# Will this change to a Trainium2 kernel pass its check?

The kernel runs 4 model parts in a row (moonenc, mixerb, ret350, qwenmoe) on the 8 cores of one Trainium2 chip. It is written with Tile and Bass and kept as a source tree under src/, which a build step joins into one file. The check builds it, runs it in the instruction-level simulator with the race detector on, and compares the outputs with a reference. The source before the change passes.

## The change

~~~diff
--- a/src/qwenmoe/attention.py
+++ b/src/qwenmoe/attention.py
@@ -1,44 +1,72 @@
 from src.common import vectors
 from src.common.base import ACT, ALU, AX, BF16, F32
 from src.qwenmoe.config import HEADS, TOKENS
-BLOCKS = ((0, 0), (1, 0), (1, 1))
-def scores(k, h):
-    nc, qT, kT = k.nc, k.buf("qw.qT"), k.buf("qw.kT")
-    rows = slice(64 * h, 64 * (h + 1))
-    ps = k.bank(3 + h, (128, 2, TOKENS), F32)
-    for j in range(2):
-        n, own = 128 * (j + 1), slice(128 * j, 128 * (j + 1))
+TURNS = ((0, 0), (1, 0), (1, 1))
+TILES = [(h, j) for h in range(HEADS) for j in range(2)]
+NAMES = ("scored", "topped", "lit", "scaled", "turned", "copied0", "copied1", "mixed", "out")
+class Attention:
+    def __init__(self, k):
+        self.k, self.nc = k, k.nc
+        self.qT, self.kT, self.v, self.top, self.sum, self.p, self.pT, self.mixT = (k.buf("qw." + n) for n in ("qT", "kT", "v", "max", "sum", "p", "pT", "mixT"))
+        self.ident, self.mask = k.buf("ident"), k.buf("qw.mask")
+        self.scores = [k.bank(b, (128, TOKENS), F32) for b in (2, 3, 4, 7)]
+        self.flat, self.out = ([k.bank(b + h, s, d) for h in range(HEADS)] for b, s, d in ((5, (128, 3, 128), BF16), (0, (128, TOKENS), F32)))
+        self.sem = {n: k.signal("qwen_" + n) for n in NAMES}
+    def done(self):
+        lists = {
+            ("scored", 4): [self.qT, self.kT, self.mask],
+            ("topped", 4): self.scores,
+            ("lit", 4): [*self.scores, self.top],
+            ("scaled", 4): [self.p, self.sum],
+            ("turned", 2): [self.p, self.ident],
+            ("copied0", 1): [self.flat[0], self.pT],
+            ("copied1", 1): [self.flat[1], self.pT],
+            ("mixed", 2): [self.v, self.pT],
+            ("out", 2): [*self.out, self.mixT, self.k.buf("columns")],
+        }
+        return {(self.sem[n], count): [t[:] for t in tiles] for (n, count), tiles in lists.items()}
+    def score(self, i, h, j):
+        nc, ps, n, own = self.nc, self.scores[i], 128 * (j + 1), slice(128 * j, 128 * (j + 1))
+        rows = slice(64 * h, 64 * (h + 1))
         for s in range(2):
-            nc.tensor.matmul(ps[:, j, 0:n], lhsT=qT[rows, s, own], rhs=kT[rows, s, 0:n], start=s == 0, stop=False, skip_group_check=True)
-        nc.tensor.matmul(ps[:, j, own], lhsT=k.buf("ident")[:], rhs=k.buf("qw.mask")[:], start=False, stop=True, skip_group_check=True)
-        nc.vector.tensor_reduce(k.buf("qw.max")[:, h, j : j + 1], ps[:, j, 0:n], axis=AX.X, op=ALU.max, negate=True)
-    return ps
-def weights(k, h, ps):
-    nc, p, total = k.nc, k.buf("qw.p"), k.buf("qw.sum")
-    for j in range(2):
-        n = 128 * (j + 1)
-        nc.scalar.activation(p[:, h, j, 0:n], ps[:, j, 0:n], ACT.Exp, bias=k.buf("qw.max")[:, h, j : j + 1], accum_out=total[:, h, j : j + 1])
-    nc.vector.reciprocal(total[:, h, :], total[:, h, :])
-    for j in range(2):
-        n = 128 * (j + 1)
-        nc.vector.tensor_scalar(p[:, h, j, 0:n], p[:, h, j, 0:n], total[:, h, j : j + 1], None, op0=ALU.mult)
-def mixed(k, h):
-    nc, p, pT, v = k.nc, k.buf("qw.p"), k.buf("qw.pT"), k.buf("qw.v")
-    ps = k.bank(5 + h, (128, 3, 128), BF16)
-    for b, (j, i) in enumerate(BLOCKS):
-        nc.tensor.transpose(ps[:, b, :], p[:, h, j, 128 * i : 128 * (i + 1)], k.buf("ident")[:])
-    nc.vector.tensor_copy(pT[:, h], ps[:])
-    out = k.bank(h, (128, TOKENS), F32)
-    cols = slice(128 * h, 128 * (h + 1))
-    nc.tensor.matmul(out[:], lhsT=v[:, 0, cols], rhs=pT[:, h, 0:2].rearrange("p b t -> p (b t)"), start=True, stop=False, skip_group_check=True)
-    nc.tensor.matmul(out[:, 128:], lhsT=v[:, 1, cols], rhs=pT[:, h, 2], start=False, stop=True, skip_group_check=True)
-    nc.scalar.activation(k.buf("qw.mixT")[:, h], out[:], ACT.Identity, bias=vectors.columns(k, "qwenmoe_b_v")[:, h : h + 1])
+            nc.tensor.matmul(ps[:, 0:n], lhsT=self.qT[rows, s, own], rhs=self.kT[rows, s, 0:n], start=s == 0, stop=False, skip_group_check=True)
+        nc.tensor.matmul(ps[:, own], lhsT=self.ident[:], rhs=self.mask[:], start=False, stop=True, skip_group_check=True).then_inc(self.sem["scored"], 1)
+        nc.vector.wait_ge(self.sem["scored"], i + 1)
+        nc.vector.tensor_reduce(self.top[:, h, j : j + 1], ps[:, 0:n], axis=AX.X, op=ALU.max, negate=True).then_inc(self.sem["topped"], 1)
+        nc.scalar.wait_ge(self.sem["topped"], i + 1)
+        nc.scalar.activation(self.p[:, h, j, 0:n], ps[:, 0:n], ACT.Exp, bias=self.top[:, h, j : j + 1], accum_out=self.sum[:, h, j : j + 1]).then_inc(self.sem["lit"], 1)
+    def scale(self, h):
+        nc = self.nc
+        nc.vector.wait_ge(self.sem["lit"], 2 * (h + 1))
+        nc.vector.reciprocal(self.sum[:, h, :], self.sum[:, h, :])
+        for j in range(2):
+            p = self.p[:, h, j, 0 : 128 * (j + 1)]
+            nc.vector.tensor_scalar(p, p, self.sum[:, h, j : j + 1], None, op0=ALU.mult).then_inc(self.sem["scaled"], 1)
+    def turn(self, h):
+        nc = self.nc
+        nc.tensor.wait_ge(self.sem["scaled"], 2 * (h + 1))
+        for b, (j, i) in enumerate(TURNS):
+            last = nc.tensor.transpose(self.flat[h][:, b, :], self.p[:, h, j, 128 * i : 128 * (i + 1)], self.ident[:])
+        last.then_inc(self.sem["turned"], 1)
+        engine, copy = ((nc.scalar, nc.scalar.copy), (nc.vector, nc.vector.tensor_copy))[h]
+        engine.wait_ge(self.sem["turned"], h + 1)
+        copy(self.pT[:, h], self.flat[h][:]).then_inc(self.sem[f"copied{h}"], 1)
+    def mix(self, h):
+        nc, out, cols = self.nc, self.out[h], slice(128 * h, 128 * (h + 1))
+        nc.tensor.wait_ge(self.sem[f"copied{h}"], 1)
+        nc.tensor.matmul(out[:], lhsT=self.v[:, 0, cols], rhs=self.pT[:, h, 0:2].rearrange("p b t -> p (b t)"), start=True, stop=False, skip_group_check=True)
+        nc.tensor.matmul(out[:, 128:], lhsT=self.v[:, 1, cols], rhs=self.pT[:, h, 2], start=False, stop=True, skip_group_check=True).then_inc(self.sem["mixed"], 1)
+        nc.scalar.wait_ge(self.sem["mixed"], h + 1)
+        bias = vectors.columns(self.k, "qwenmoe_b_v")[:, h : h + 1]
+        nc.scalar.activation(self.mixT[:, h], out[:], ACT.Identity, bias=bias).then_inc(self.sem["out"], 1)
 def emit(k):
-    ps = [scores(k, h) for h in range(HEADS)]
-    for h in range(HEADS):
-        weights(k, h, ps[h])
-    for h in range(HEADS):
-        mixed(k, h)
+    a = Attention(k)
+    with k.tc.tile_critical(name="qwen_attention", done=a.done()):
+        for i, (h, j) in enumerate(TILES):
+            a.score(i, h, j)
+        for step in (a.scale, a.turn, a.mix):
+            for h in range(HEADS):
+                step(h)
     flat = lambda n: k.buf(n)[:].rearrange("p h t -> p (h t)")
     k.exchange.gather(k.buf("qw.mixall")[:].rearrange("p r h t -> p r (h t)"), flat("qw.mixT"), "R p f -> S p R f")
 
--- a/src/ret350/retention.py
+++ b/src/ret350/retention.py
@@ -1,28 +1,39 @@
 from src.common.base import ALU, F32
 from src.common.kernel import LOG_EXP
-from src.common.matmul import accumulate
 from src.ret350.config import BLOCKS, HALF, KSCALE, TOKENS
+ORDER = (2, 3, 0, 1)
+OUT = ((2, ORDER[:2]), (3, ORDER[:2]), (0, ORDER), (1, ORDER))
+NAMES = ("fed", "faded", "mixed", "measured", "copied")
+def halves(t):
+    return t.rearrange("p (m u h) -> p u m h", u=2, h=2)
 def emit(k):
     nc = k.nc
-    qT, kT, v, pT, mix, stats = (k.buf("rt." + n) for n in ("qT", "kT", "v", "pT", "mix", "stats"))
-    parts = lambda t: t.rearrange("p (m u h) -> p u m h", u=2, h=2)
-    for u in (2, 3, 0, 1):
-        ps, fade = k.bank(u, (128, TOKENS), F32), k.buf("rt.fade")[:, u % 2, :]
-        own = slice(u, None, BLOCKS)
-        if u >= 2:
-            accumulate(nc, ps[:], [(kT[:, s, own], qT[:, s, :]) for s in range(2)])
-            nc.vector.scalar_tensor_tensor(pT[:, u, :], ps[:], KSCALE, fade, op0=ALU.mult, op1=ALU.mult)
-        else:
-            half = ps[:, 0 : TOKENS // 2]
-            accumulate(nc, half, [(kT[:, s, own], parts(qT[:, s, :])[:, 0]) for s in range(2)])
-            nc.vector.scalar_tensor_tensor(parts(pT[:, u, :])[:, 0], half.rearrange("p (m h) -> p m h", h=2), KSCALE, parts(fade)[:, 1], op0=ALU.mult, op1=ALU.mult)
+    qT, kT, v, pT, mix, stats, fade = (k.buf("rt." + n) for n in ("qT", "kT", "v", "pT", "mix", "stats", "fade"))
+    scores = {u: k.bank(u, (128, TOKENS), F32) for u in ORDER}
+    out = [k.bank(4 + u, (128, HALF), F32) for u in range(BLOCKS)]
+    fed, faded, mixed, measured, copied = (k.signal("ret_" + n) for n in NAMES)
+    done = {(fed, BLOCKS): [qT, kT], (faded, BLOCKS): [fade, *scores.values()], (mixed, BLOCKS): [pT, v], (measured, BLOCKS): [stats, *out], (copied, BLOCKS): [mix, *out]}
+    with k.tc.tile_critical(name="retention", done={key: [t[:] for t in tiles] for key, tiles in done.items()}):
+        for i, u in enumerate(ORDER):
+            for s in range(2):
+                q = qT[:, s, :] if u >= 2 else halves(qT[:, s, :])[:, 0]
+                ps = scores[u][:] if u >= 2 else scores[u][:, 0 : TOKENS // 2]
+                last = nc.tensor.matmul(ps, lhsT=kT[:, s, u::BLOCKS], rhs=q, start=s == 0, stop=s == 1)
+            last.then_inc(fed, 1)
+            nc.vector.wait_ge(fed, i + 1)
+            table = fade[:, u % 2, :]
+            args = (pT[:, u, :], ps, table) if u >= 2 else (halves(pT[:, u, :])[:, 0], ps.rearrange("p (m h) -> p m h", h=2), halves(table)[:, 1])
+            nc.vector.scalar_tensor_tensor(args[0], args[1], KSCALE, args[2], op0=ALU.mult, op1=ALU.mult).then_inc(faded, 1)
+        for i, (block, seen) in enumerate(OUT):
+            nc.tensor.wait_ge(faded, len(seen))
+            for n, u in enumerate(seen):
+                last = nc.tensor.matmul(out[block][:], lhsT=pT[:, u, block::BLOCKS], rhs=v[:, u, :], start=n == 0, stop=n == len(seen) - 1)
+            last.then_inc(mixed, 1)
+            nc.vector.wait_ge(mixed, i + 1)
+            nc.vector.bn_stats(stats[:, block, :], out[block][:]).then_inc(measured, 1)
+            nc.scalar.wait_ge(measured, i + 1)
+            nc.scalar.copy(mix[:, block, :], out[block][:]).then_inc(copied, 1)
     k.table(LOG_EXP)
-    for b, seen in ((1, (2, 3)), (0, (2, 3, 0, 1))):
-        ps = k.bank(4 + b, (128, 2, HALF), F32)
-        for h in range(2):
-            accumulate(nc, ps[:, h, :], [(pT[:, u, 2 * b + h :: BLOCKS], v[:, u, :]) for u in seen])
-            nc.vector.bn_stats(stats[:, 2 * b + h, :], ps[:, h, :])
-        nc.scalar.copy(mix[:, 2 * b : 2 * b + 2, :], ps[:])
     k.exchange.scatter(k.buf("rt.statsall")[:], stats[:], "R (S a) u c -> S (u a) R c")
     k.exchange.scatter(k.buf("rt.mixall")[:], mix[:], "R (S a) u c -> S (u a) R c")
     k.warm(14, 3)
~~~

## Review

The change moves attention and retention into tile_critical blocks with hand-made semaphores. Where in src/ are tile_critical, signal and bank defined or used, and which other files already use such blocks?

~~~text
$ grep -rnE 'tile_critical|def signal|\.signal\(|def bank|def buf|def table|def warm|alloc_semaphore|\.bank\(' src
src/qwenmoe/start.py:3:def tables(k):
src/qwenmoe/start.py:6:        ps = k.bank(7, (128, 2, 128), BF16)
src/qwenmoe/plan.py:9:def bufs():
src/qwenmoe/attention.py:8:    ps = k.bank(3 + h, (128, 2, TOKENS), F32)
src/qwenmoe/attention.py:27:    ps = k.bank(5 + h, (128, 3, 128), BF16)
src/qwenmoe/attention.py:31:    out = k.bank(h, (128, TOKENS), F32)
src/qwenmoe/out_proj.py:9:        ps = k.bank(2 + u, (128, COLS), F32)
src/qwenmoe/qkv.py:9:        ps = k.bank(j, (128, 2, TOKENS), F32)
src/qwenmoe/qkv.py:22:    ps, cols = k.bank(2, (128, 2, COLS), F32), slice(2 * COLS, 3 * COLS)
src/mixerb/channel_mlp.py:10:    ps = k.bank(4, (128, CC, ROWS), F32)
src/mixerb/plan.py:11:def bufs():
src/mixerb/channel_norm.py:15:    px = k.bank(6, (128, CC, ROWS), F32)
src/mixerb/channel_norm.py:18:    ps = k.bank(7, (128, KC, ROWS), BF16)
src/mixerb/token_mix.py:11:    ps = k.bank(0, (128, TC, PER_CORE), F32)
src/mixerb/token_mix.py:22:        ps = k.bank(1 + g, (ROWS, 4, PER_CORE), F32)
src/ret350/start.py:3:def tables(k):
src/ret350/start.py:6:        ps = k.bank(7 - i, (128, 4, 128), BF16)
src/ret350/mlp.py:17:    ps = k.bank(4, shape, F32)
src/ret350/gate.py:16:        ps = k.bank(4 + h, (128, 4, ROWS), F32)
src/ret350/plan.py:18:def bufs():
src/ret350/out_proj.py:6:    ps = k.bank(0, (128, KC, ROWS), F32)
src/ret350/retention.py:10:        ps, fade = k.bank(u, (128, TOKENS), F32), k.buf("rt.fade")[:, u % 2, :]
src/ret350/retention.py:21:        ps = k.bank(4 + b, (128, 2, HALF), F32)
src/ret350/qkvg.py:9:        banks = [k.bank(2 * j + s, (128, TOKENS), F32) for s in range(2)]
src/ret350/qkvg.py:17:        ps = k.bank(4 + u, (128, 2 * HALF), F32)
src/common/arena.py:53:    def bank(self, first, shape, dtype):
src/common/stream.py:35:        self.ring = [tc.alloc_semaphore(f"stream{i}") for i in range(RING)]
src/common/stream.py:48:        with self.tc.tile_critical(name="load_" + names[0].replace(".", "_"), done={(sem, DMA_INC * len(todo)): [self.arena.get(n)[:] for n in names]}) as section:
src/common/mlp.py:19:    banks = [k.bank(BANKS[g], (128, part.stop - part.start, rows), F32) for g, part in enumerate(parts)]
src/common/mlp.py:20:    fed, summed, lit, over = (k.signal("mlp_" + n) for n in ("fed", "summed", "lit", "over"))
src/common/mlp.py:26:    with k.tc.tile_critical(name="mlp", done=done):
src/common/signals.py:6:            self.known[name] = self.tc.alloc_semaphore(name)
src/common/hand_over.py:4:    ps = k.bank(bank, (rows, chunks, 128), BF16)
src/common/consts.py:4:def bufs(first, last):
src/common/vectors.py:17:def bufs(first, last):
src/common/vectors.py:27:    ps = k.bank(bank, (128, COUNT), BF16)
src/common/norms.py:22:    ps = k.bank(bank, (128, n), F32)
src/common/kernel.py:11:    def buf(self, name):
src/common/kernel.py:13:    def bank(self, first, shape, dtype):
src/common/kernel.py:14:        return self.arena.bank(first, shape, dtype)
(55 lines in all)
~~~

The result points to src/common/arena.py line 53 for bank, src/common/signals.py line 6 for signals and src/common/mlp.py line 26 for an existing critical block. How does bank place its tiles?

~~~text
$ cat -n src/common/arena.py | sed -n '1,80p'
1	from dataclasses import dataclass
2	from src.common.base import PSUM, nbytes
3	SBUF_BYTES = 205 * 1024
4	BANK_BYTES = 2048
5	BANKS = 8
6	ALIGN = 64
7	@dataclass(frozen=True)
8	class Buf:
9	    name: str
10	    shape: tuple
11	    dtype: object
12	    first: str
13	    last: str
14	    @property
15	    def size(self):
16	        n = nbytes(self.dtype)
17	        for d in self.shape[1:]:
18	            n *= d
19	        return -(-n // ALIGN) * ALIGN
20	def solve(bufs, stages):
21	    at = {s: i for i, s in enumerate(stages)}
22	    placed, offsets = [], {}
23	    for b in sorted(bufs, key=lambda b: (-b.size, at[b.first])):
24	        assert b.name not in offsets and at[b.first] <= at[b.last], b
25	        taken = sorted((o, o + p.size) for o, p in placed if at[p.first] <= at[b.last] and at[b.first] <= at[p.last])
26	        offset = 0
27	        for low, high in taken:
28	            if offset + b.size <= low:
29	                break
30	            offset = max(offset, high)
31	        placed.append((offset, b))
32	        offsets[b.name] = offset
33	    return offsets, max(o + p.size for o, p in placed)
34	class Arena:
35	    def __init__(self, tc, stack, bufs, stages):
36	        self.bufs = {b.name: b for b in bufs}
37	        self.stages = stages
38	        self.offsets, self.used = solve(bufs, stages)
39	        assert self.used <= SBUF_BYTES, f"the plan needs {self.used} of {SBUF_BYTES} bytes"
40	        self.sbuf = stack.enter_context(tc.tile_pool(name="arena", bufs=1))
41	        self.psum = stack.enter_context(tc.tile_pool(name="banks", bufs=1, space=PSUM))
42	        self.stage = stages[0]
43	        self.live, self.count = {}, 0
44	    def enter(self, stage):
45	        self.stage = stage
46	    def get(self, name):
47	        b, at = self.bufs[name], self.stages.index
48	        assert at(b.first) <= at(self.stage) <= at(b.last), f"{name} used in {self.stage}, planned {b.first}..{b.last}"
49	        if name not in self.live:
50	            tag = name.replace(".", "_")
51	            self.live[name] = self.sbuf.tile(list(b.shape), b.dtype, name=tag, tag=tag, offset=self.offsets[name])
52	        return self.live[name]
53	    def bank(self, first, shape, dtype):
54	        self.count += 1
55	        tag = f"bank{first}_{self.count}"
56	        return self.psum.tile(list(shape), dtype, name=tag, tag=tag, offset=first * BANK_BYTES)
~~~

The first result also named src/common/mlp.py, lines 19 to 26, where an existing critical block uses hand-made signals. How does that block pair its waits, its increments and its done lists?

~~~text
$ cat -n src/common/mlp.py | sed -n '1,60p'
1	from dataclasses import dataclass
2	from src.common.base import ACT, ALU, F32
3	BANKS = (0, 1, 2, 3)
4	@dataclass
5	class Mlp:
6	    hT: object
7	    up: object
8	    pairs: object
9	    hidT: object
10	    down: object
11	    out: object
12	    groups: list
13	    bias: object = None
14	    wide: object = None
15	def emit(k, m):
16	    nc, (_, chunks, rows) = k.nc, m.hidT.shape
17	    per_bank = 512 // rows
18	    parts = [slice(a, min(a + per_bank, chunks)) for a in range(0, chunks, per_bank)]
19	    banks = [k.bank(BANKS[g], (128, part.stop - part.start, rows), F32) for g, part in enumerate(parts)]
20	    fed, summed, lit, over = (k.signal("mlp_" + n) for n in ("fed", "summed", "lit", "over"))
21	    n = len(parts)
22	    done = {(fed, n): [m.hT[:], m.up[:]], (lit, n): [b[:] for b in banks], (over, 1): [m.hidT[:], m.down[:], m.out[:]]}
23	    if m.bias is not None:
24	        done[(summed, n)] = [k.buf("columns")[:]]
25	        done[(lit, n)].append(m.wide[:])
26	    with k.tc.tile_critical(name="mlp", done=done):
27	        for g, (part, ps) in enumerate(zip(parts, banks)):
28	            for c in range(part.start, part.stop):
29	                last = _group(nc, ps[:, c - part.start, :], m.pairs(c))
30	            last.then_inc(fed, 1)
31	            _light(nc, m, g, part, ps, fed, summed, lit)
32	        ready = 0
33	        for out, operands in m.groups:
34	            for c in range(chunks):
35	                if c // per_bank >= ready:
36	                    ready += 1
37	                    nc.tensor.wait_ge(lit, ready)
38	                lhsT, rhs = operands(c)
39	                last = nc.tensor.matmul(out, lhsT=lhsT, rhs=rhs, start=c == 0, stop=c == chunks - 1, skip_group_check=True)
40	        last.then_inc(over, 1)
41	def _group(nc, out, pairs):
42	    for i, (lhsT, rhs) in enumerate(pairs):
43	        last = nc.tensor.matmul(out, lhsT=lhsT, rhs=rhs, start=i == 0, stop=i == len(pairs) - 1)
44	    return last
45	def _light(nc, m, g, part, ps, fed, summed, lit):
46	    src = ps[:]
47	    if m.bias is None:
48	        nc.scalar.wait_ge(fed, g + 1)
49	    else:
50	        src = m.wide[:, g % 2, 0 : part.stop - part.start, :]
51	        nc.vector.wait_ge(fed, g + 1)
52	        if g >= 2:
53	            nc.vector.wait_ge(lit, g - 1)
54	        nc.vector.tensor_tensor(src, ps[:], m.bias[:, part].unsqueeze(2).to_broadcast(list(ps.shape)), op=ALU.add).then_inc(summed, 1)
55	        nc.scalar.wait_ge(summed, g + 1)
56	    nc.scalar.activation(m.hidT[:, part, :], src, ACT.Gelu_apprx_tanh).then_inc(lit, 1)
57	def transposed(w, hidT, out):
58	    def group(c):
59	        cols = slice(128 * c, 128 * (c + 1))
60	        return out[:, c, :], lambda m: (w[:, m, cols], hidT[:, m, :])
~~~

In arena.py, line 56 places every bank tile at a fixed offset under a fresh tag, so overlap is likely handled by the pool. In mlp.py, lines 22 to 25 build the done lists: hT and up under fed, the banks under lit, hidT, down and out under over, and with a bias also columns under summed and wide under lit. Where does the library define a critical block and its done lists?

~~~text
$ grep -rnE 'tile_critical|\bdone\b|CriticalSection|critical' lib/concourse
(library or docs, not printed)
~~~

The grep pointed to lib/concourse/tile_rust.pyi line 849 for tile_critical and lines 823 to 829 for barriers that give no order in a critical body. What does that signature promise about entry waits, done lists, semaphore values and tile release?

~~~text
$ cat -n lib/concourse/tile_rust.pyi | sed -n '843,922p'
(library or docs, not printed)
~~~

Lines 849 to 855 of the stub showed the parameter list of tile_critical, with nothing on the meaning of done lists, entry waits or release. Which pages in docs/ describe critical blocks, the done argument and same-engine ordering within such a block?

~~~text
$ grep -rnE 'tile_critical|done=|same engine|in-order|pipelin|drain' docs
(library or docs, not printed)
~~~

The grep pointed to docs/trainium-docs/engines/02-vector-engine.md lines 313 to 355, on the Vector drain and on pairs of Vector instructions without a wait. In the change, reciprocal on self.sum precedes tensor_scalar reading the same column with no wait between. When is such a pair a race?

~~~text
$ cat -n docs/trainium-docs/engines/02-vector-engine.md | sed -n '313,380p'
(library or docs, not printed)
~~~

Line 325 reports a trn2 measurement in the default relaxed mode: a tensor_reduce statistic taken as the per-partition scalar of the very next Vector instruction came out stale when no semaphore stood between. It adds that Tile supplies the semaphore for data dependencies and that raw Bass has to write it. Line 333 says that a held instruction starts after all earlier Vector instructions have finished. Do the Tile page's critical-block rules and the race detector treat such a same-engine pair as a race?

~~~text
$ grep -rnE '(same.engine|Critical sections|tile_critical|in a critical|critical section).*(race|wait|order|semaphore|done|enter|release|write)' docs/programming-models/02-tile.md
grep: docs/programming-models/02-tile.md: No such file or directory
~~~

That path did not exist. Lines elsewhere in docs/ should hold the same rules: which lines state how a race detector or a critical block treats two instructions on one engine, and how the done lists act?

~~~text
$ grep -rnE 'race detector.*(engine|order|same)|(same.engine|one engine).*(race|semaphore)|tile_critical.*(done|order|wait|race|body|inside)|`done`|done=\{|critical section.*(wait|order|semaphore)' docs/trainium-docs/programming-models
(library or docs, not printed)
~~~

The grep pointed to docs/trainium-docs/programming-models/02-tile.md lines 118 to 140: between two instructions of a critical body Tile places no wait, also when both are on one engine. What do these lines say of entry waits, of the coverage and exclusivity of done lists, and of the tiles accessed?

~~~text
$ cat -n docs/trainium-docs/programming-models/02-tile.md | sed -n '114,172p'
(library or docs, not printed)
~~~

Lines 118 to 172 showed that with done= Tile orders each body instruction behind what came earlier on its tensors (line 153), that the values count from entry, and that item 2 leaves the order of the body's instructions among themselves to the kernel. Does the simulator's race detector treat two accesses on one engine without a wait as unordered?

~~~text
$ grep -rnE '(race).*(same.engine|one engine|own engine|in.order|pipelin|same queue)|(same.engine|one engine|own engine).*(race|not ordered|unordered|RAW|read.after.write)' lib/concourse
(library or docs, not printed)
~~~

That grep showed no line on the detector's treatment of one engine. The Vector page names the race detector at lines 333, 342 and 354, among others. What do the other docs lines that name it say of two accesses on one engine without a semaphore?

~~~text
$ grep -rnE 'race.detect.*|detect_race.*|same-engine (RAW|read|write|data|depend|hazard).*' docs
(library or docs, not printed)
~~~

The grep showed 04-gpsimd-engine.md line 145, an unwaited pair reported on Pool, and 02-psum.md line 206, bank conflicts between engines; no line seen said outright that the detector reports the Vector case. The open hazards are the reciprocal pair, bank reuse at the entries, signal counts and engine order. Does the run report the unguarded reciprocal pair?

## Verdict

1. The change puts attention and retention into tile_critical blocks with hand-made semaphores and one PSUM bank per score tile or retention output.
2. Before, this was ordinary code, whose data dependencies get semaphores from Tile (02-vector-engine.md line 325). Between two instructions of a body Tile places no wait, also when both are on one engine (02-tile.md line 118; item 2, line 169).
3. Counts: in attention, scored, topped, lit and scaled reach 4, turned, mixed and out 2, each copied signal 1. In retention, each of the five signals reaches 4. These match the done keys, and counts start at entry (line 157). signals.py was seen at one line only, so sharing of these names is likely closed, not proved.
4. Engine order: each wait in the diff stands after its increment in traced order, so no cycle shows inside the bodies.
5. Banks: arena.py line 56 places them; with done=, ordering a body's instructions behind earlier users of their tensors falls to Tile (line 153). How the pool handles overlapping tiles was not read; likely covered.
6. Retention: each output bank goes through mixed, then measured, before the copy; faded guards pT.
7. Main risk: scale(h) issues reciprocal into self.sum[:, h, :] and then tensor_scalar on Vector, which reads self.sum[:, h, j : j + 1] as its scalar. Reciprocal increments nothing and no wait stands between. 02-vector-engine.md line 325 reports stale scalars of this kind for a tensor_reduce statistic, on trn2 in the default relaxed mode; a reciprocal is likely no safer. All operands start in one quadrant, so by the rules of lines 337 to 340 tensor_scalar is not held. The detector's code was not found, but it likely reports this read-after-write.

Forecast: data race.

## The check

~~~text
tile_stack_moonenc_mixerb_ret350_qwenmoe.py: 51 modules, 1415 lines
E   concourse.bass_interp.WorkerRaceCondition: Worker process crashed during simulation: 1 (exit code 1), 2 (exit code 1), 3 (exit code 1), 4 (exit code 1), 5 (exit code 1), 6 (exit code 1), 7 (exit code 1), 8 (exit code 1)
E   Worker 1 raised bass_rust.RaceCondition: Single-core race (core 0)
E   READ(qw_sum_3569) without proper synchronization with prior op WRITE(qw_sum_3569) which is DVE instruction #164, but this READ is only synchronized with DVE instructions through #161.
E   Prior Instruction I-3612 : DVE Reciprocal wait:S[qwen_lit]>=2 out=[dt.float32@qw_sum_3569_set:[[4, 128], [1, 2]]] in=[dt.float32@qw_sum_3569_set:[[4, 128], [1, 2]]]  layer=timed_kernel/qw.attn
E   Current Instruction I-3613 : DVE TensorScalarPtr out=[dt.bfloat16@qw_p_3570_set:[[1024, 128], [1, 128]]] in=[dt.bfloat16@qw_p_3570_set:[[1024, 128], [1, 128]], dt.float32@qw_sum_3569_set:[[4, 128], [1, 1]]] op0=AluOpType.mult reverse0=False op1=AluOpType.bypass reverse1=False apply_transpose=False is_tensor_scalar_addr=False is_scalar_tensor_tensor=False is_tensor_tensor_scan=False negate_second_output=False  update:S[qwen_scaled]++1 layer=timed_kernel/qw.attn
E   Prior WRITE AP: PhysicalAccessPattern(ap=[[4, 128], [1, 2]], offset=0, dtype=dt.float32, dynamic_ap_info=None, memref='qw_sum_3569', memsetref='qw_sum_3569_set', shape_register=None, bass_ap=None)
E   Current READ AP: PhysicalAccessPattern(ap=[[4, 128], [1, 1]], offset=0, dtype=dt.float32, dynamic_ap_info=None, memref='qw_sum_3569', memsetref='qw_sum_3569_set', shape_register=None, bass_ap=None)
E   Shadow view of prior WRITE:2122
E   Shadow view of current READ:2115
E   Prior Instruction Traceback:
E     File "test_sim_stack_moonenc_mixerb_ret350_qwenmoe.py", line 1161, in test_tile_stack_moonenc_mixerb_ret350_qwenmoe
E       _rtest()
E     File "test_sim_stack_moonenc_mixerb_ret350_qwenmoe.py", line 867, in test_tile_stack_moonenc_mixerb_ret350_qwenmoe
E       _ret = tile_stack_moonenc_mixerb_ret350_qwenmoe_kernel(tc, ins, outs)
E     File "src/main.py:8, in tile_stack_moonenc_mixerb_ret350_qwenmoe_kernel
E       schedule__run(tc, stack, {name: whole(t) for name, t in ins.items()}, [whole(t) for t in outs])
E     File "src/schedule.py:86, in schedule__run
E       step()
E     File "src/schedule.py:73, in <lambda>
E       out["qw.attn"] = [lambda: store(0, 0, 5), lambda: store(1, 0, 5), lambda: store(2, 128, 4), lambda: qwenmoe_attention__emit(k)]
E     File "src/qwenmoe/attention.py:69, in qwenmoe_attention__emit
E       step(h)
E     File "src/qwenmoe/attention.py:41, in scale
E       nc.vector.reciprocal(self.sum[:, h, :], self.sum[:, h, :])
E   Current Instruction Traceback:
E     File "test_sim_stack_moonenc_mixerb_ret350_qwenmoe.py", line 1161, in test_tile_stack_moonenc_mixerb_ret350_qwenmoe
E       _rtest()
E     File "test_sim_stack_moonenc_mixerb_ret350_qwenmoe.py", line 867, in test_tile_stack_moonenc_mixerb_ret350_qwenmoe
E       _ret = tile_stack_moonenc_mixerb_ret350_qwenmoe_kernel(tc, ins, outs)
E     File "src/main.py:8, in tile_stack_moonenc_mixerb_ret350_qwenmoe_kernel
E       schedule__run(tc, stack, {name: whole(t) for name, t in ins.items()}, [whole(t) for t in outs])
E     File "src/schedule.py:86, in schedule__run
E       step()
E     File "src/schedule.py:73, in <lambda>
E       out["qw.attn"] = [lambda: store(0, 0, 5), lambda: store(1, 0, 5), lambda: store(2, 128, 4), lambda: qwenmoe_attention__emit(k)]
E     File "src/qwenmoe/attention.py:69, in qwenmoe_attention__emit
E       step(h)
E     File "src/qwenmoe/attention.py:44, in scale
E       nc.vector.tensor_scalar(p, p, self.sum[:, h, j : j + 1], None, op0=common_base__ALU.mult).then_inc(self.sem["scaled"], 1)
E   caused by RuntimeError: in instruction I-3613: OpDebugInfo(OpDebugInfoData { op_name: None, tensorizer_id: None, filename: Some("tile_stack_moonenc_mixerb_ret350_qwenmoe.py"), lineno: Some(913), bass_funcname: Some("qwenmoe_attention__Attention.scale"), kernel_name: Some("test_tile_stack_moonenc_mixerb_ret350_qwenmoe:timed_kernel/qw.attn"), 
E   (The other workers' errors are in this exception's `raised`, and on stderr.)
1 failed
~~~

## Finding the cause

The run answered yes: the detector named the READ of qw_sum by I-3613 after the WRITE by I-3612, from lines 44 and 41 of src/qwenmoe/attention.py. Which exact lines hold NAMES, the done lists and scale, and does anything else there read a result on its own engine without a wait?

~~~text
$ cat -n src/qwenmoe/attention.py | sed -n '1,72p'
1	from src.common import vectors
2	from src.common.base import ACT, ALU, AX, BF16, F32
3	from src.qwenmoe.config import HEADS, TOKENS
4	TURNS = ((0, 0), (1, 0), (1, 1))
5	TILES = [(h, j) for h in range(HEADS) for j in range(2)]
6	NAMES = ("scored", "topped", "lit", "scaled", "turned", "copied0", "copied1", "mixed", "out")
7	class Attention:
8	    def __init__(self, k):
9	        self.k, self.nc = k, k.nc
10	        self.qT, self.kT, self.v, self.top, self.sum, self.p, self.pT, self.mixT = (k.buf("qw." + n) for n in ("qT", "kT", "v", "max", "sum", "p", "pT", "mixT"))
11	        self.ident, self.mask = k.buf("ident"), k.buf("qw.mask")
12	        self.scores = [k.bank(b, (128, TOKENS), F32) for b in (2, 3, 4, 7)]
13	        self.flat, self.out = ([k.bank(b + h, s, d) for h in range(HEADS)] for b, s, d in ((5, (128, 3, 128), BF16), (0, (128, TOKENS), F32)))
14	        self.sem = {n: k.signal("qwen_" + n) for n in NAMES}
15	    def done(self):
16	        lists = {
17	            ("scored", 4): [self.qT, self.kT, self.mask],
18	            ("topped", 4): self.scores,
19	            ("lit", 4): [*self.scores, self.top],
20	            ("scaled", 4): [self.p, self.sum],
21	            ("turned", 2): [self.p, self.ident],
22	            ("copied0", 1): [self.flat[0], self.pT],
23	            ("copied1", 1): [self.flat[1], self.pT],
24	            ("mixed", 2): [self.v, self.pT],
25	            ("out", 2): [*self.out, self.mixT, self.k.buf("columns")],
26	        }
27	        return {(self.sem[n], count): [t[:] for t in tiles] for (n, count), tiles in lists.items()}
28	    def score(self, i, h, j):
29	        nc, ps, n, own = self.nc, self.scores[i], 128 * (j + 1), slice(128 * j, 128 * (j + 1))
30	        rows = slice(64 * h, 64 * (h + 1))
31	        for s in range(2):
32	            nc.tensor.matmul(ps[:, 0:n], lhsT=self.qT[rows, s, own], rhs=self.kT[rows, s, 0:n], start=s == 0, stop=False, skip_group_check=True)
33	        nc.tensor.matmul(ps[:, own], lhsT=self.ident[:], rhs=self.mask[:], start=False, stop=True, skip_group_check=True).then_inc(self.sem["scored"], 1)
34	        nc.vector.wait_ge(self.sem["scored"], i + 1)
35	        nc.vector.tensor_reduce(self.top[:, h, j : j + 1], ps[:, 0:n], axis=AX.X, op=ALU.max, negate=True).then_inc(self.sem["topped"], 1)
36	        nc.scalar.wait_ge(self.sem["topped"], i + 1)
37	        nc.scalar.activation(self.p[:, h, j, 0:n], ps[:, 0:n], ACT.Exp, bias=self.top[:, h, j : j + 1], accum_out=self.sum[:, h, j : j + 1]).then_inc(self.sem["lit"], 1)
38	    def scale(self, h):
39	        nc = self.nc
40	        nc.vector.wait_ge(self.sem["lit"], 2 * (h + 1))
41	        nc.vector.reciprocal(self.sum[:, h, :], self.sum[:, h, :])
42	        for j in range(2):
43	            p = self.p[:, h, j, 0 : 128 * (j + 1)]
44	            nc.vector.tensor_scalar(p, p, self.sum[:, h, j : j + 1], None, op0=ALU.mult).then_inc(self.sem["scaled"], 1)
45	    def turn(self, h):
46	        nc = self.nc
47	        nc.tensor.wait_ge(self.sem["scaled"], 2 * (h + 1))
48	        for b, (j, i) in enumerate(TURNS):
49	            last = nc.tensor.transpose(self.flat[h][:, b, :], self.p[:, h, j, 128 * i : 128 * (i + 1)], self.ident[:])
50	        last.then_inc(self.sem["turned"], 1)
51	        engine, copy = ((nc.scalar, nc.scalar.copy), (nc.vector, nc.vector.tensor_copy))[h]
52	        engine.wait_ge(self.sem["turned"], h + 1)
53	        copy(self.pT[:, h], self.flat[h][:]).then_inc(self.sem[f"copied{h}"], 1)
54	    def mix(self, h):
55	        nc, out, cols = self.nc, self.out[h], slice(128 * h, 128 * (h + 1))
56	        nc.tensor.wait_ge(self.sem[f"copied{h}"], 1)
57	        nc.tensor.matmul(out[:], lhsT=self.v[:, 0, cols], rhs=self.pT[:, h, 0:2].rearrange("p b t -> p (b t)"), start=True, stop=False, skip_group_check=True)
58	        nc.tensor.matmul(out[:, 128:], lhsT=self.v[:, 1, cols], rhs=self.pT[:, h, 2], start=False, stop=True, skip_group_check=True).then_inc(self.sem["mixed"], 1)
59	        nc.scalar.wait_ge(self.sem["mixed"], h + 1)
60	        bias = vectors.columns(self.k, "qwenmoe_b_v")[:, h : h + 1]
61	        nc.scalar.activation(self.mixT[:, h], out[:], ACT.Identity, bias=bias).then_inc(self.sem["out"], 1)
62	def emit(k):
63	    a = Attention(k)
64	    with k.tc.tile_critical(name="qwen_attention", done=a.done()):
65	        for i, (h, j) in enumerate(TILES):
66	            a.score(i, h, j)
67	        for step in (a.scale, a.turn, a.mix):
68	            for h in range(HEADS):
69	                step(h)
70	    flat = lambda n: k.buf(n)[:].rearrange("p h t -> p (h t)")
71	    k.exchange.gather(k.buf("qw.mixall")[:].rearrange("p r h t -> p r (h t)"), flat("qw.mixT"), "R p f -> S p R f")
~~~

Lines 6, 16 to 26 and 38 to 44 hold the names, the done lists and scale. A second unguarded read of the same kind was not seen in lines 28 to 61. Does a semaphore between reciprocal and the two tensor_scalar instructions clear the race and let the rest of the check run through?

The message names READ(qw_sum) by I-3613, the Vector tensor_scalar of line 44, after WRITE(qw_sum) by I-3612, the reciprocal of line 41, in src/qwenmoe/attention.py on core 0. The read is synchronized with Vector instructions through 161 only, and the write is instruction 164. The change put both into the tile_critical body of line 64, where Tile places no wait between two instructions of the body, also when both are on one engine; before, they were ordinary code, whose data dependencies get semaphores from Tile. Line 41 carries no then_inc, and the wait of line 40 precedes it, so it covers the Scalar accumulations and not the reciprocal. A semaphore counted once per head by the reciprocal, and waited for at h + 1 before line 42, orders both tensor_scalar reads.

~~~diff
--- a/src/qwenmoe/attention.py
+++ b/src/qwenmoe/attention.py
@@ -3,7 +3,7 @@
 from src.qwenmoe.config import HEADS, TOKENS
 TURNS = ((0, 0), (1, 0), (1, 1))
 TILES = [(h, j) for h in range(HEADS) for j in range(2)]
-NAMES = ("scored", "topped", "lit", "scaled", "turned", "copied0", "copied1", "mixed", "out")
+NAMES = ("scored", "topped", "lit", "inverted", "scaled", "turned", "copied0", "copied1", "mixed", "out")
 class Attention:
     def __init__(self, k):
         self.k, self.nc = k, k.nc
@@ -17,6 +17,7 @@
             ("scored", 4): [self.qT, self.kT, self.mask],
             ("topped", 4): self.scores,
             ("lit", 4): [*self.scores, self.top],
+            ("inverted", 2): [self.sum],
             ("scaled", 4): [self.p, self.sum],
             ("turned", 2): [self.p, self.ident],
             ("copied0", 1): [self.flat[0], self.pT],
@@ -38,7 +39,8 @@
     def scale(self, h):
         nc = self.nc
         nc.vector.wait_ge(self.sem["lit"], 2 * (h + 1))
-        nc.vector.reciprocal(self.sum[:, h, :], self.sum[:, h, :])
+        nc.vector.reciprocal(self.sum[:, h, :], self.sum[:, h, :]).then_inc(self.sem["inverted"], 1)
+        nc.vector.wait_ge(self.sem["inverted"], h + 1)
         for j in range(2):
             p = self.p[:, h, j, 0 : 128 * (j + 1)]
             nc.vector.tensor_scalar(p, p, self.sum[:, h, j : j + 1], None, op0=ALU.mult).then_inc(self.sem["scaled"], 1)
~~~

The race on qw_sum should go away, because both tensor_scalar instructions of each head now wait for that head's reciprocal. The kernel likely passes the whole check, with outputs equal to the reference within tolerance; the retention block raised nothing in the output printed so far.

~~~text
tile_stack_moonenc_mixerb_ret350_qwenmoe.py: 51 modules, 1417 lines
Relative error of output 0 in the simulator: 4.237e-03
Relative error of output 1 in the simulator: 5.106e-03
Relative error of output 2 in the simulator: 7.607e-03
Relative error of output 3 in the simulator: 8.337e-03
1 passed
~~~

The fix was run again with one part left out at a time (lines of the changed kernel):
- src/qwenmoe/attention.py:6: needed; without it: E   KeyError: 'inverted'
- src/qwenmoe/attention.py:20: not needed, the check passes without it.
- src/qwenmoe/attention.py:41: needed; without it: E   concourse.bass_interp.WorkerRaceCondition: Worker process crashed during simulation: 1 (exit code 1), 2 (exit code 1), 3 (exit code 1), 4 (exit code 1), 5 (exit code 1), 6 (exit code 1), 7 (exit c

What is left of the fix, which passes:

~~~diff
--- a/src/qwenmoe/attention.py
+++ b/src/qwenmoe/attention.py
@@ -3,7 +3,7 @@
 from src.qwenmoe.config import HEADS, TOKENS
 TURNS = ((0, 0), (1, 0), (1, 1))
 TILES = [(h, j) for h in range(HEADS) for j in range(2)]
-NAMES = ("scored", "topped", "lit", "scaled", "turned", "copied0", "copied1", "mixed", "out")
+NAMES = ("scored", "topped", "lit", "inverted", "scaled", "turned", "copied0", "copied1", "mixed", "out")
 class Attention:
     def __init__(self, k):
         self.k, self.nc = k, k.nc
@@ -38,7 +38,8 @@
     def scale(self, h):
         nc = self.nc
         nc.vector.wait_ge(self.sem["lit"], 2 * (h + 1))
-        nc.vector.reciprocal(self.sum[:, h, :], self.sum[:, h, :])
+        nc.vector.reciprocal(self.sum[:, h, :], self.sum[:, h, :]).then_inc(self.sem["inverted"], 1)
+        nc.vector.wait_ge(self.sem["inverted"], h + 1)
         for j in range(2):
             p = self.p[:, h, j, 0 : 128 * (j + 1)]
             nc.vector.tensor_scalar(p, p, self.sum[:, h, j : j + 1], None, op0=ALU.mult).then_inc(self.sem["scaled"], 1)
~~~

## Why

In src/qwenmoe/attention.py the change put the Vector reciprocal (line 41) and the Vector tensor_scalar that reads its result (line 44) into a tile_critical body, where Tile places no wait between two instructions, also on one engine (docs/trainium-docs/programming-models/02-tile.md, line 118). The reciprocal carried no then_inc, and the qwen_lit wait stands before it. The run raised RaceCondition on qw_sum: the WRITE was DVE instruction 164, the READ was synchronized only through 161. With qwen_inverted incremented by the reciprocal and awaited at h + 1, the check passed; without the line 41 edit, which holds both increment and wait, it failed with WorkerRaceCondition. In these runs the reciprocal and the tensor_scalar reading its result passed as ordinary code, raced in the critical body with no wait between them, and passed there with a semaphore between them.

Read before the verdict: src/common/arena.py:1-80, src/common/mlp.py:1-60, lib/concourse/tile_rust.pyi:843-922, docs/trainium-docs/engines/02-vector-engine.md:313-380, docs/trainium-docs/programming-models/02-tile.md:114-172.
